# Will this change to a Trainium2 kernel pass its check?

The kernel runs 3 model parts in a row (sdxl, openelm, qwen317) on the 8 cores of one Trainium2 chip. It is written with Tile and Bass and kept as a source tree under src/, which a build step joins into one file. The check builds it, runs it in the instruction-level simulator with the race detector on, and compares the outputs with a reference. The source before the change passes.

## The change

~~~diff
--- a/src/openelm/hand_over.py
+++ b/src/openelm/hand_over.py
@@ -1,4 +1,3 @@
-from src.common.kernel import Act
 from src.common.order import section
 from src.common.outputs import to_rank_zero
 from src.openelm import qkv
--- a/src/qwen317/ffn.py
+++ b/src/qwen317/ffn.py
@@ -1,7 +1,7 @@
 from src.common.arena import BF16
 from src.common.banks import Banks
 from src.common.consts import vec
-from src.common.exchange import ALL, all_gather, send
+from src.common.exchange import all_gather, send
 from src.common.kernel import Act, Alu
 from src.common.matmul import accumulate, gated
 from src.common.order import section
--- a/src/sdxl/ln1.py
+++ b/src/sdxl/ln1.py
@@ -3,24 +3,17 @@
 from src.common.kernel import Act, Alu
 from src.common.warm import warm
 from src.sdxl.config import EPS
-def stats_dve(s, x, st, bn):
+def stats(s, x, st, bn):
     dve = s.dve
     for i in range(4):
         n = dve.did(dve.eng.bn_stats(out=bn[:, i, :], in_=x[:, 320 * i:320 * i + 320]))
     dve.wait(dve, n)
     return dve.did(dve.eng.bn_aggr(out=st[:, 0:2], in_=bn))
-def stats_act(s, x, st, junk):
-    act = s.act
-    act.wait(act, act.did(act.eng.activation(junk[:, :], x[:, :], Act.Copy, accum_out=st[:, 2:3])))
-    act.wait(act, act.did(act.eng.activation(st[:, 0:1], st[:, 2:3], Act.Copy, scale=-1.0 / 1280)))
-    return act.did(act.eng.activation(junk[:, :], x[:, :], Act.Square, bias=st[:, 0:1], accum_out=st[:, 1:2]))
-def normalize(s, x, xn, st, by_act, n):
-    act, dve = s.act, s.dve
-    r = st[:, 3:4]
-    act.wait(act if by_act else dve, n)
-    act.wait(act, act.did(act.eng.activation(r, st[:, 1:2], Act.Ln, scale=1.0 / 1280 if by_act else 1.0, bias=s.k.eps[EPS])))
-    dve.wait(act, act.did(act.eng.activation(r, r, Act.Exp, scale=-0.5)))
-    return dve.did(dve.eng.tensor_scalar(out=xn[:, :], in0=x[:, :], scalar1=st[:, 0:1], scalar2=r, op0=Alu.add if by_act else Alu.subtract, op1=Alu.mult))
+def rstd(s, st, n):
+    act, r = s.act, st[:, 2:3]
+    act.wait(s.dve, n)
+    act.wait(act, act.did(act.eng.activation(r, st[:, 1:2], Act.Ln, bias=s.k.eps[EPS])))
+    return act.did(act.eng.activation(r, r, Act.Exp, scale=-0.5))
 def turn(s, normed):
     k, t, pe, act, dve = s.k, s.k.t, s.pe, s.act, s.dve
     banks = t.banks("ln1", "turned")
@@ -43,14 +36,17 @@
             ready[kk] = dve, dve.did(dve.eng.tensor_scalar(out=out, in0=src, scalar1=g, scalar2=b, op0=Alu.mult, op1=Alu.add))
     return {kk: ready[kk] for kk in (4, 0, 5, 6, 1, 7, 2, 8, 3, 9)}
 def run(s):
-    t, st = s.k.t, s.k.t["st1"]
+    t, st, dve = s.k.t, s.k.t["st1"], s.dve
     s.act.eng.preload_act_table_set("natural_log_exp_and_others")
     copy = turn_vectors(s, 0, t.bank("ln1", "vectors"))
     warm(s, 10, "ln1")
-    a = stats_dve(s, t["x0"], st[:, 0:4], st[:, 16:40].rearrange("p (a b) -> p a b", b=6))
-    b = stats_act(s, t["x1"], st[:, 4:8], t["junk"])
-    normed = [normalize(s, t["x0"], t["xn0"], st[:, 0:4], False, a)]
-    s.dve.wait(s.dve, copy())
-    normed.append(normalize(s, t["x1"], t["xn1"], st[:, 4:8], True, b))
+    found = [rstd(s, st[:, 4 * j:4 * j + 4], stats(s, t[f"x{j}"], st[:, 4 * j:4 * j + 4], st[:, 8 + 24 * j:32 + 24 * j].rearrange("p (a b) -> p a b", b=6)))
+             for j in range(2)]
+    normed = []
+    for j in range(2):
+        dve.wait(s.act, found[j])
+        normed.append(dve.did(dve.eng.tensor_scalar(out=t[f"xn{j}"][:, :], in0=t[f"x{j}"][:, :], scalar1=st[:, 4 * j:4 * j + 1],
+                                                    scalar2=st[:, 4 * j + 2:4 * j + 3], op0=Alu.subtract, op1=Alu.mult)))
+    dve.wait(dve, copy())
     return turn(s, normed)
 
--- a/src/sdxl/plan.py
+++ b/src/sdxl/plan.py
@@ -38,7 +38,6 @@
     ("y0R", 166912, [128, 8, 640], BF16, "s_ffn", "e_ffn"),
     *((f"x{j}", 156672 + 2560 * j, [128, 1280], BF16, "setup", "s_self") for j in range(2)),
     *((f"xn{j}", 161792 + 2560 * j, [128, 1280], BF16, "s_self", "s_self") for j in range(2)),
-    ("junk", 146432, [128, 1280], BF16, "s_self", "s_self"),
     ("st1", 132608, [128, 64], F32, "s_self", "s_self"),
     ("st2", 132864, [128, 30], F32, "s_self", "s_self"),
     ("hT", 177152, [128, 10, 256], BF16, "s_self", "s_self"),
--- a/src/sdxl/qkv.py
+++ b/src/sdxl/qkv.py
@@ -30,7 +30,7 @@
             cols = slice(128 * i, 128 * i + m)
             project("q", i, m, HALF, lambda kk: t["s_wq"][:, kk, cols], hT, (dve, act)[i % 2], t["qT"][0:m, i, :], SCALE)
         s.finished(s.pe, "s_wq", "s_wk", "s_wv", "hT", "xn0", "xn1", "ident", "vstage0")
-        s.finished(act, "qT", "hT", "junk", "st1", "vecs0", "epsc", "x1", *k.pair)
+        s.finished(act, "qT", "hT", "st1", "vecs0", "epsc", *k.pair)
         s.finished(dve, "qT", "hT", "st1", "vecs0", "x0", "x1", "xn0", "xn1", *k.pair)
 def exchange(k):
     t = k.t
~~~

## Review

The diff rewrites the statistics of src/sdxl/ln1.py so that both rows use the vector engine, and moves the wait on copy() behind both normalizations. Which engine does copy() use, what does turn() read, and what order do the lines of this file set between them before the change?

~~~text
$ cat -n src/sdxl/ln1.py | sed -n '1,60p'
1	from src.common.arena import BF16
2	from src.common.consts import turn_vectors, vec
3	from src.common.kernel import Act, Alu
4	from src.common.warm import warm
5	from src.sdxl.config import EPS
6	def stats_dve(s, x, st, bn):
7	    dve = s.dve
8	    for i in range(4):
9	        n = dve.did(dve.eng.bn_stats(out=bn[:, i, :], in_=x[:, 320 * i:320 * i + 320]))
10	    dve.wait(dve, n)
11	    return dve.did(dve.eng.bn_aggr(out=st[:, 0:2], in_=bn))
12	def stats_act(s, x, st, junk):
13	    act = s.act
14	    act.wait(act, act.did(act.eng.activation(junk[:, :], x[:, :], Act.Copy, accum_out=st[:, 2:3])))
15	    act.wait(act, act.did(act.eng.activation(st[:, 0:1], st[:, 2:3], Act.Copy, scale=-1.0 / 1280)))
16	    return act.did(act.eng.activation(junk[:, :], x[:, :], Act.Square, bias=st[:, 0:1], accum_out=st[:, 1:2]))
17	def normalize(s, x, xn, st, by_act, n):
18	    act, dve = s.act, s.dve
19	    r = st[:, 3:4]
20	    act.wait(act if by_act else dve, n)
21	    act.wait(act, act.did(act.eng.activation(r, st[:, 1:2], Act.Ln, scale=1.0 / 1280 if by_act else 1.0, bias=s.k.eps[EPS])))
22	    dve.wait(act, act.did(act.eng.activation(r, r, Act.Exp, scale=-0.5)))
23	    return dve.did(dve.eng.tensor_scalar(out=xn[:, :], in0=x[:, :], scalar1=st[:, 0:1], scalar2=r, op0=Alu.add if by_act else Alu.subtract, op1=Alu.mult))
24	def turn(s, normed):
25	    k, t, pe, act, dve = s.k, s.k.t, s.pe, s.act, s.dve
26	    banks = t.banks("ln1", "turned")
27	    views = [b.bitcast(BF16).rearrange("p (k n) -> p k n", k=4) for b in banks]
28	    turned, ready = {}, {}
29	    for j in range(2):
30	        pe.wait(dve, normed[j])
31	        for kk in range(10):
32	            inst = pe.eng.transpose(views[kk // 4][:, kk % 4, 128 * j:128 * j + 128], t[f"xn{j}"][:, 256 * (kk // 2) + kk % 2:256 * (kk // 2) + 256:2], t["ident"][:, :])
33	            if kk % 4 == 3 or kk == 9:
34	                turned[kk // 4] = pe.did(inst)
35	    for kk in range(10):
36	        out, src = t["hT"][:, kk, :], views[kk // 4][:, kk % 4, :]
37	        g, b = (vec(k, name, 5 * (kk % 2) + kk // 2) for name in ("sdxl_g_a", "sdxl_b_a"))
38	        if kk < 4:
39	            act.wait(pe, turned[kk // 4])
40	            ready[kk] = act, act.did(act.eng.activation(out, src, Act.Identity, bias=b, scale=g))
41	        else:
42	            dve.wait(pe, turned[kk // 4])
43	            ready[kk] = dve, dve.did(dve.eng.tensor_scalar(out=out, in0=src, scalar1=g, scalar2=b, op0=Alu.mult, op1=Alu.add))
44	    return {kk: ready[kk] for kk in (4, 0, 5, 6, 1, 7, 2, 8, 3, 9)}
45	def run(s):
46	    t, st = s.k.t, s.k.t["st1"]
47	    s.act.eng.preload_act_table_set("natural_log_exp_and_others")
48	    copy = turn_vectors(s, 0, t.bank("ln1", "vectors"))
49	    warm(s, 10, "ln1")
50	    a = stats_dve(s, t["x0"], st[:, 0:4], st[:, 16:40].rearrange("p (a b) -> p a b", b=6))
51	    b = stats_act(s, t["x1"], st[:, 4:8], t["junk"])
52	    normed = [normalize(s, t["x0"], t["xn0"], st[:, 0:4], False, a)]
53	    s.dve.wait(s.dve, copy())
54	    normed.append(normalize(s, t["x1"], t["xn1"], st[:, 4:8], True, b))
55	    return turn(s, normed)
~~~

Those lines show copy() called between the two normalizations before the change, and the diff moves it behind both, while turn() uses vec() on the scalar engine (kk 0 to 3) behind a wait on the tensor engine; the body of copy() was not shown. Where are turn_vectors, vec and the tile vecs0, named in src/sdxl/qkv.py of the diff, defined and used?

~~~text
$ grep -rnE 'turn_vectors|vecs0|def vec\b|vecs\{|vstage' src
src/sdxl/rows.py:1:from src.common.consts import turn_vectors
src/sdxl/rows.py:17:        copy = turn_vectors(s, 1, t.bank("rows", "vectors"))
src/sdxl/rows.py:33:                                          "cvR", "cP", "cPT", "cmT", "c_xn", "f_xn", "stl", "vstage1")), *k.pair)
src/sdxl/qkv.py:32:        s.finished(s.pe, "s_wq", "s_wk", "s_wv", "hT", "xn0", "xn1", "ident", "vstage0")
src/sdxl/qkv.py:33:        s.finished(act, "qT", "hT", "junk", "st1", "vecs0", "epsc", "x1", *k.pair)
src/sdxl/qkv.py:34:        s.finished(dve, "qT", "hT", "st1", "vecs0", "x0", "x1", "xn0", "xn1", *k.pair)
src/sdxl/ln1.py:2:from src.common.consts import turn_vectors, vec
src/sdxl/ln1.py:48:    copy = turn_vectors(s, 0, t.bank("ln1", "vectors"))
src/common/consts.py:16:    ("vecs0", 131584, [128, 20], F32, "s_self", "s_self"),
src/common/consts.py:18:    ("vstage0", 209152, [5, 512], BF16, "setup", "s_self"),
src/common/consts.py:19:    ("vstage1", 206080, [5, 1536], BF16, "setup", "s_rows"),
src/common/consts.py:62:    out, stage = [], k.t[f"vstage{group}"]
src/common/consts.py:67:def turn_vectors(s, group, bank):
src/common/consts.py:73:            inst = s.pe.eng.transpose(ps[:, 8 * last:8 * last + rows], t[f"vstage{group}"][0:rows, a + i:a + width:tiles], t["ident"][0:rows, 0:rows])
src/common/consts.py:82:            n = s.dve.did(s.dve.eng.tensor_copy(t[f"vecs{group}"][:, b:b + rows * tiles].rearrange("p (i n) -> p i n", n=rows), src))
src/common/consts.py:86:def vec(k, name, i=0, n=1):
src/common/consts.py:89:    return k.t[f"vecs{group}"][:, col + i:col + i + n]
~~~

The grep pointed to turn_vectors at src/common/consts.py:67 and vec at line 86, with a copy on the vector engine at line 82. What does copy() return, what does it wait on, and does vec() or turn_vectors() add any wait for the reader of vecs0?

~~~text
$ cat -n src/common/consts.py | sed -n '36,92p'
36	    pool.did(pool.eng.memset(t["mixS"][:], 0.0))
37	    lanes = t["lanes2"]
38	    n = pool.did(pool.eng.memset(lanes[:], 1.0))
39	    for sign, base in ((1, 0), (-1, 63)):
40	        pool.wait(pool, n)
41	        n = pool.did(pool.eng.affine_select(out=lanes[:], in_=lanes[:], pattern=[[sign, 128]], compare_op=Alu.is_ge, fill=0.0, base=base, channel_multiplier=-64 * sign))
42	    s.finished(pool, identf, t["ident"], t["epsc"], t["mixS"], lanes)
43	def make_pairs(s):
44	    t, pool = s.k.t, s.pool
45	    identf, pair2, pair4 = t["identf"], t["pair2"], t["pair4"]
46	    do = lambda inst: pool.wait(pool, pool.did(inst))
47	    do(pool.eng.tensor_tensor(out=pair2[:, 0:64], in0=identf[:, 0:64], in1=identf[:, 64:128], op=Alu.add))
48	    do(pool.eng.tensor_tensor(out=pair4[:, 0:32], in0=pair2[:, 0:32], in1=pair2[:, 32:64], op=Alu.add))
49	    do(pool.eng.tensor_scalar(out=pair2[:, 0:64], in0=pair2[:, 0:64], scalar1=0.5, scalar2=None, op0=Alu.mult))
50	    pool.did(pool.eng.tensor_copy(pair2[:, 64:128], pair2[:, 0:64]))
51	    for q in range(1, 4):
52	        pool.did(pool.eng.tensor_copy(pair4[:, 32 * q:32 * q + 32], pair4[:, 0:32]))
53	    s.finished(pool, identf, pair2, pair4)
54	def make_orders(s):
55	    t, pool = s.k.t, s.pool
56	    identf = t["identf"]
57	    pool.did(pool.eng.tensor_copy(t["permS"][:, :].rearrange("p (c m t) -> p c m t", c=2, m=4), identf[:, :].rearrange("p (m c t) -> p c m t", m=4, c=2)))
58	    pool.did(pool.eng.tensor_copy(t["permE"][:, :].rearrange("p (q m t) -> p q m t", q=4, m=2), identf[:, :].rearrange("p (m q t) -> p q m t", m=2, q=4)))
59	    pool.did(pool.eng.tensor_copy(t["pickQ"][:, :].rearrange("p (q t) -> p q t", q=4), identf[:, :].rearrange("p (q e) -> p q e", q=4)[:, :, 0:16]))
60	    s.finished(pool, identf, t["permS"], t["permE"], t["pickQ"])
61	def small_loads(k, group):
62	    out, stage = [], k.t[f"vstage{group}"]
63	    for name, (a, _) in places(group).items():
64	        _, rows, width, _ = VECTORS[name]
65	        out.append((stage, stage[0:rows, a:a + width], k.ins[name].rearrange("(r n) -> r n", r=rows)))
66	    return out
67	def turn_vectors(s, group, bank):
68	    t, ps, last = s.k.t, bank.bitcast(BF16), 0
69	    for name, (a, b) in places(group).items():
70	        _, rows, width, tiles = VECTORS[name]
71	        for i in range(tiles):
72	            col = b + rows * i
73	            inst = s.pe.eng.transpose(ps[:, 8 * last:8 * last + rows], t[f"vstage{group}"][0:rows, a + i:a + width:tiles], t["ident"][0:rows, 0:rows])
74	            last += 1
75	    m = s.pe.did(inst)
76	    def copy():
77	        s.dve.wait(s.pe, m)
78	        n, last = 0, 0
79	        for name, (a, b) in places(group).items():
80	            _, rows, width, tiles = VECTORS[name]
81	            src = ps[:, 8 * last:8 * (last + tiles)].rearrange("p (i n) -> p i n", n=8)[:, :, 0:rows]
82	            n = s.dve.did(s.dve.eng.tensor_copy(t[f"vecs{group}"][:, b:b + rows * tiles].rearrange("p (i n) -> p i n", n=rows), src))
83	            last += tiles
84	        return n
85	    return copy
86	def vec(k, name, i=0, n=1):
87	    group = VECTORS[name][0]
88	    col = places(group)[name][1]
89	    return k.t[f"vecs{group}"][:, col + i:col + i + n]
~~~

The last result placed the copy into vecs0 on the vector engine at src/common/consts.py:82, and the diff leans on did and wait to order it. Where are did, wait and finished defined, so that the meaning of a count and of a repeated wait can be read?

~~~text
$ grep -rnE 'def (did|wait|finished|section|preload|__enter__|__exit__)\b|race|known|seen' src/common
src/common/order.py:8:        self.n, self.seen = 0, {}
src/common/order.py:9:    def did(self, inst):
src/common/order.py:13:    def wait(self, lane, n=None):
src/common/order.py:15:        if self.seen.get(lane.name, 0) < n:
src/common/order.py:17:            self.seen[lane.name] = n
src/common/order.py:35:    def finished(self, lane, *tensors):
src/common/order.py:41:def section(k, name):
~~~

The first lines show copy() waiting for the transposes at line 77 and returning a vector-engine count, with no wait added by vec(); the grep pointed to src/common/order.py:8-41. Do did and wait use one semaphore per engine, and could a section or a skipped wait cover the scalar engine's read of vecs0?

~~~text
$ cat -n src/common/order.py | sed -n '1,60p'
1	from contextlib import contextmanager
2	from concourse import mybir
3	class Lane:
4	    def __init__(self, name, eng, sem):
5	        self.name, self.eng, self.sem = name, eng, sem
6	        self.start()
7	    def start(self):
8	        self.n, self.seen = 0, {}
9	    def did(self, inst):
10	        inst.then_inc(self.sem, 1)
11	        self.n += 1
12	        return self.n
13	    def wait(self, lane, n=None):
14	        n = lane.n if n is None else n
15	        if self.seen.get(lane.name, 0) < n:
16	            self.eng.wait_ge(lane.sem, n)
17	            self.seen[lane.name] = n
18	    def copy(self, out, src, scale=None):
19	        if self.name == "act":
20	            return self.did(self.eng.copy(out, src) if scale is None else self.eng.activation(out, src, mybir.ActivationFunctionType.Copy, scale=scale))
21	        if scale is None:
22	            return self.did(self.eng.tensor_copy(out, src))
23	        return self.did(self.eng.tensor_scalar(out=out, in0=src, scalar1=scale, scalar2=None, op0=mybir.AluOpType.mult))
24	    def take(self, pe, n, out, src, scale=None):
25	        self.wait(pe, n)
26	        return self.copy(out, src, scale)
27	class Section:
28	    def __init__(self, k, done):
29	        self.k, self.done, self.last = k, done, []
30	        self.pe, self.act, self.dve, self.pool = (k.lanes[n] for n in ("pe", "act", "dve", "pool"))
31	        for lane in k.lanes.values():
32	            lane.start()
33	    def ready(self, lane, n, *tensors):
34	        self.done.setdefault((lane.sem, n), []).extend(t[:] for t in tensors)
35	    def finished(self, lane, *tensors):
36	        self.last.append((lane, [self.k.t[t] if isinstance(t, str) else t for t in tensors]))
37	    def close(self):
38	        for lane, tensors in self.last:
39	            self.ready(lane, lane.n, *tensors)
40	@contextmanager
41	def section(k, name):
42	    done = {}
43	    with k.tc.tile_critical(name=name, done=done):
44	        s = Section(k, done)
45	        yield s
46	        s.close()
~~~

Those lines show one count per engine, and a wait is skipped where the engine has itself already seen that count; nothing in Lane or Section adds an order for the scalar engine. The read of vecs0 behind turned[0] therefore stays open. How do the libraries detect and report a race and an unwritten read?

~~~text
$ grep -rnE '[Rr]ace.?detect|data race|[Uu]ninit|unwritten|happens.?before|vector.?clock' docs
(library or docs, not printed)
~~~

The documentation gives a rule in docs/trainium-docs/memories/02-psum.md:206, that it is a conflict when two engines reach the same bank and quadrant of PSUM with no order between them; how an unwritten SBUF read is reported was not shown. Open hazards are vecs0 read early by the scalar engine, PSUM banks, and the removed tile junk. Where are the ln1 banks and remaining junk users?

~~~text
$ grep -rnE '"ln1"|"junk"|"st1"|"s_self"|sdxl_g_a|sdxl_b_a' src
src/main.py:8:STEPS = ["setup", "s_self", "s_ckv", "s_mix", "s_oproj", "s_cq", "s_rows", "s_ag", "s_ffn", "s_rs", "e_in", "e_kv", "e_attn", "e_ag", "e_ffn", "e_rs",
src/sdxl/plan.py:3:    "ln1": [("turned", (0, 1, 2), ()), ("vectors", (7,), ()), ("spare", (6,), ())],
src/sdxl/plan.py:15:    ("s_wq", 0, [128, 10, 320], BF16, "setup", "s_self"),
src/sdxl/plan.py:16:    ("s_wk", 6400, [128, 10, 320], BF16, "setup", "s_self"),
src/sdxl/plan.py:17:    ("s_wv", 12800, [128, 10, 320], BF16, "setup", "s_self"),
src/sdxl/plan.py:39:    *((f"x{j}", 156672 + 2560 * j, [128, 1280], BF16, "setup", "s_self") for j in range(2)),
src/sdxl/plan.py:40:    *((f"xn{j}", 161792 + 2560 * j, [128, 1280], BF16, "s_self", "s_self") for j in range(2)),
src/sdxl/plan.py:41:    ("junk", 146432, [128, 1280], BF16, "s_self", "s_self"),
src/sdxl/plan.py:42:    ("st1", 132608, [128, 64], F32, "s_self", "s_self"),
src/sdxl/plan.py:43:    ("st2", 132864, [128, 30], F32, "s_self", "s_self"),
src/sdxl/plan.py:44:    ("hT", 177152, [128, 10, 256], BF16, "s_self", "s_self"),
src/sdxl/plan.py:45:    ("qT", 187392, [128, 3, 256], BF16, "s_self", "s_self"),
src/sdxl/plan.py:46:    ("kTo", 188928, [128, 3, 256], BF16, "s_self", "s_self"),
src/sdxl/plan.py:47:    ("kTr", 190464, [128, 3, 256], BF16, "s_self", "s_self"),
src/sdxl/plan.py:48:    ("vo", 192000, [128, 2, 320], BF16, "s_self", "s_self"),
src/sdxl/plan.py:49:    ("vr", 193280, [128, 2, 320], BF16, "s_self", "s_self"),
src/sdxl/plan.py:50:    ("P", 194560, [128, 4, 512], BF16, "s_self", "s_self"),
src/sdxl/plan.py:51:    ("PT", 198656, [128, 2, 4, 256], BF16, "s_self", "s_self"),
src/sdxl/qkv.py:33:        s.finished(act, "qT", "hT", "junk", "st1", "vecs0", "epsc", "x1", *k.pair)
src/sdxl/qkv.py:34:        s.finished(dve, "qT", "hT", "st1", "vecs0", "x0", "x1", "xn0", "xn1", *k.pair)
src/sdxl/ln1.py:26:    banks = t.banks("ln1", "turned")
src/sdxl/ln1.py:37:        g, b = (vec(k, name, 5 * (kk % 2) + kk // 2) for name in ("sdxl_g_a", "sdxl_b_a"))
src/sdxl/ln1.py:46:    t, st = s.k.t, s.k.t["st1"]
src/sdxl/ln1.py:48:    copy = turn_vectors(s, 0, t.bank("ln1", "vectors"))
src/sdxl/ln1.py:49:    warm(s, 10, "ln1")
src/sdxl/ln1.py:51:    b = stats_act(s, t["x1"], st[:, 4:8], t["junk"])
src/common/consts.py:3:VECTORS = {"sdxl_g_a": (0, 5, 256, 2), "sdxl_b_a": (0, 5, 256, 2), "sdxl_b_gate": (1, 5, 128, 1), "sdxl_b_up": (1, 5, 128, 1),
src/common/consts.py:16:    ("vecs0", 131584, [128, 20], F32, "s_self", "s_self"),
src/common/consts.py:18:    ("vstage0", 209152, [5, 512], BF16, "setup", "s_self"),
~~~

The plan puts turned in banks 0 to 2 and vectors in bank 7 (src/sdxl/plan.py:3), so no bank is shared between them, and the grep shows junk at ln1.py:51, plan.py:41 and qkv.py:33 in src. Which library text tells whether an unordered write and read is flagged by order or by time?

~~~text
$ grep -rnE '[Rr]ace|[Uu]ninit|unwritten' lib/concourse
(library or docs, not printed)
~~~

The grep of lib/concourse listed mostly lines with the word trace and did not show how a conflict is judged; lib/concourse/bass.py:1412 shows race detection on by default in the constructor of Bass. Which documentation lines state whether race detection follows semaphores rather than time?

~~~text
$ grep -rnE 'detect_race_conditions|RaceCondition|race detector (flags|reports|checks|raises|orders|sees)|never written|reads? of (bytes|SBUF|memory)|finds? (every|a) race' docs
(library or docs, not printed)
~~~

No printed line settled whether an order gap is judged by semaphores alone, but the grep pointed to docs/trainium-docs/engines/02-vector-engine.md:354, by which the race detector reports a hang of two vector instructions that this page defines. Could the new back-to-back order of bn_aggr, bn_stats and tensor_scalar from the diff meet that condition?

~~~text
$ cat -n docs/trainium-docs/engines/02-vector-engine.md | sed -n '318,358p'
(library or docs, not printed)
~~~

Among the conditions of that page's hang is a first instruction that takes two tensors from SBUF whose start quadrants differ; the bn_stats, bn_aggr and tensor_scalar calls of the diff have one tensor input each, pointer scalars aside, so no hang is shown. The vector engine's reads of bn_aggr's output follow it through found. Does the code around src/sdxl/qkv.py:30-34 in the diff put any scalar-engine wait before ln1's run?

~~~text
$ cat -n src/sdxl/qkv.py | sed -n '1,36p'
1	from src.common.exchange import to_sibling
2	from src.common.matmul import accumulate
3	from src.common.order import section
4	from src.common.warm import warm
5	from src.sdxl import ln1
6	from src.sdxl.config import HALF, HEADS, SCALE, SLOTS
7	def run(k):
8	    t = k.t
9	    with section(k, "qkv") as s:
10	        act, dve, pool = s.act, s.dve, s.pool
11	        s.finished(pool, "kTo")
12	        pool.did(pool.eng.memset(t["kTo"][64:128, 2, :], 0.0))
13	        ready = ln1.run(s)
14	        warm(s, 2, "qkv")
15	        hT = lambda kk: t["hT"][:, kk, :]
16	        def project(what, i, m, n, lhs, rhs, lane, out, scale=None):
17	            ps = t.bank("qkv", what, i)[0:m, 0:n]
18	            lane.take(s.pe, accumulate(s, ps, lhs, rhs, ready, ready=ready), out, ps, scale)
19	        for i, m in enumerate(SLOTS):
20	            cols = slice(128 * i, 128 * i + m)
21	            project("k", i, m, HALF, lambda kk: t["s_wk"][:, kk, cols], hT, (act, dve)[i % 2], t["kTo"][0:m, i, :])
22	        s.ready(act, act.n, t["kTo"])
23	        s.ready(dve, dve.n, t["kTo"])
24	        for j in range(2):
25	            project("v", j, 128, 64 * HEADS, lambda kk: t["hT"][:, kk, 128 * j:128 * j + 128], lambda kk: t["s_wv"][:, kk, :],
26	                    (dve, act)[j], t["vo"][:, j, :])
27	        s.ready(act, act.n, t["vo"])
28	        s.ready(dve, dve.n, t["vo"])
29	        for i, m in enumerate(SLOTS):
30	            cols = slice(128 * i, 128 * i + m)
31	            project("q", i, m, HALF, lambda kk: t["s_wq"][:, kk, cols], hT, (dve, act)[i % 2], t["qT"][0:m, i, :], SCALE)
32	        s.finished(s.pe, "s_wq", "s_wk", "s_wv", "hT", "xn0", "xn1", "ident", "vstage0")
33	        s.finished(act, "qT", "hT", "junk", "st1", "vecs0", "epsc", "x1", *k.pair)
34	        s.finished(dve, "qT", "hT", "st1", "vecs0", "x0", "x1", "xn0", "xn1", *k.pair)
35	def exchange(k):
36	    t = k.t
~~~

Line 13 runs ln1 with no earlier scalar-engine wait in the section, and line 14 calls warm on "qkv" straight after turn(), where the tensor engine has no wait behind copy(). Which bank does warm write for "qkv", and is it bank 7, still read by copy()?

~~~text
$ grep -rnE '^    "qkv":|def warm|spare|eng\.matmul\(' src
src/sdxl/cross_kv.py:36:            inst = pe.eng.matmul(ps, t["memT"][:, kk, :], t["s_wckv"][:, :, kk, :], start=kk == 0, stop=kk == 15)
src/sdxl/cross.py:76:                inst = pe.eng.matmul(mp[64 * p:64 * p + 64, lo + b, :], cv[:, 128 * i + 64 * p:128 * i + 64 * p + 64], t["cPT"][:, i, 64 * p:64 * p + 64], start=True, stop=True)
src/sdxl/cross.py:88:                inst = pe.eng.matmul(ps[rows, b, :], t["cqT"][rows, b0 + b, :], t["ckT"][rows, b0 + b, :], start=True, stop=True)
src/sdxl/attn.py:23:            inst = s.pe.eng.matmul(ps[:, 256 * half:256 * half + 256], t["qT"][rows, i, 128 * j:128 * j + 128], keys[rows, i, :], start=True, stop=True)
src/sdxl/attn.py:55:                inst = s.pe.eng.matmul(mp[p:p + 64, :], v[:, 64 * hd:64 * hd + 64], t["PT"][:, hd % 2, kt, :], start=kt == 0, stop=kt == 3)
src/sdxl/plan.py:3:    "ln1": [("turned", (0, 1, 2), ()), ("vectors", (7,), ()), ("spare", (6,), ())],
src/sdxl/plan.py:4:    "qkv": [("spare", (6,), ()), ("k", (4, 5, 6), ("spare",)), ("v", (7, 0), ()), ("q", (1, 2, 3), ())],
src/sdxl/plan.py:5:    "attn": [("scores", (0, 1), ()), ("turned", (2, 3), ()), ("mixed", (4, 5, 6), ()), ("spare", (7,), ())],
src/sdxl/plan.py:7:    "rows": [("sums", (0, 1), ()), ("small", (2,), ()), ("turned", (3,), ()), ("vectors", (7,), ()), ("spare", (6,), ())],
src/sdxl/plan.py:9:              ("turned", (4, 5, 3), ("queries",)), ("spare", (7,), ("keys_turned",)),
src/sdxl/plan.py:10:              ("mixed", (6, 7), ("keys_turned", "queries_turned", "spare")), ("next", (0, 1), ("scores",))],
src/sdxl/plan.py:11:    "ffn": [("spare", (7,), ()), ("ring", tuple(range(8)), ("spare",))],
src/sdxl/plan.py:12:    "sum": [("sums", (6, 7), ()), ("spare", (4,), ())],
src/qwen317/plan.py:4:    "q_ffn": [("gated", (0, 1, 2, 3), ()), ("turned", (4, 5), ()), ("spare", (7,), ()), ("ring", (6, 7, 0, 1), ("gated", "spare"))],
src/qwen317/plan.py:5:    "q_sum": [("sums", (2, 3), ()), ("spare", (4,), ())],
src/qwen317/ffn.py:31:                inst = pe.eng.matmul(ps[:, 0:HALF], t["q_hT"][:, i, :], t[w][:, i, cols], start=i == 0, stop=i == KT - 1)
src/qwen317/ffn.py:77:            pe.eng.matmul(p[0:64, b, 0:256], t["pickQ"][:, :], t["resid"][:, 256 * b:256 * b + 256], start=True, stop=False)
src/qwen317/ffn.py:81:                inst = pe.eng.matmul(p[0:64, b, 0:256], t["ident"][0:64, 0:64], t["q_rsR"][:, r, 256 * b:256 * b + 256], start=False, stop=r == 7)
src/common/quarter.py:5:        inst = s.pe.eng.matmul(ps[32 * q:32 * q + 32, a:a + n], s.k.t["ident"][:, lanes[lane]], y[:, f:f + n], start=True, stop=True)
src/common/quarter.py:13:    act.wait(pe, pe.did(pe.eng.matmul(small[:, 0:1], k.t["pair4"][:, :], ss, start=True, stop=True)))
src/common/warm.py:1:def warm(s, n, stage):
src/common/warm.py:4:    bank = s.k.t.bank(stage, "spare")
src/common/warm.py:6:        s.pe.eng.matmul(bank, ident[:, :], moving, start=True, stop=True)
src/common/fold.py:8:        s.pe.eng.matmul(pair[:, b, 0:320], ident[:, :], resid[:, 320 * b:320 * b + 320], start=True, stop=False)
src/common/fold.py:12:        inst = s.pe.eng.matmul(pair[:, b, 0:320], s.k.t["lanes2"][:, :], row[:, 320 * b:320 * b + 320], start=alone, stop=alone)
src/common/fold.py:20:                inst = pe.eng.matmul(pair[64 * c:64 * c + 64, b, 0:320], lhs(i), w(i)[:, col:col + 320],
src/common/fold.py:34:    m = pe.did(pe.eng.matmul(small[:, 0:2], k.t["pair2"][:, :], mom, start=True, stop=True))
src/common/matmul.py:7:        inst = s.pe.eng.matmul(ps, lhs(i), rhs(i), start=first and i == steps[0], stop=last and i == steps[-1])
src/openelm/attn.py:14:        pe.eng.matmul(ps, t["e_qT"][:, j, :], t["kvR"][0:64, j, :], start=True, stop=False)
src/openelm/attn.py:15:        scored.append(pe.did(pe.eng.matmul(ps, t["ident"][:, :], t["e_mask"][:, :], start=False, stop=True)))
src/openelm/attn.py:37:                inst = pe.eng.matmul(pm[64 * pp:64 * pp + 64, j], t["e_v"][:, j, kt, :], rhs, start=kt == 0, stop=kt == 1)
src/openelm/attn.py:41:    pe.eng.matmul(p, t["identf"][:, :], t["resid"][:, 0:384], start=True, stop=False)
src/openelm/attn.py:45:            inst = pe.eng.matmul(p[32 * q:32 * q + 32, :], t["e_mT"][:, i, :], t["e_wo"][:, i, 384 * q:384 * q + 384], start=False, stop=i == 5)
src/openelm/plan.py:5:    "e_attn": [("scores", (0, 1, 2), ()), ("turned", (3, 4, 5), ()), ("values", (6,), ()), ("spare", (7,), ()), ("mixed", (7,), ("spare",)),
src/openelm/plan.py:7:    "e_ffn": [("spare", (7,), ()), ("ring", tuple(range(8)), ("spare",))],
src/openelm/plan.py:8:    "e_sum": [("sums", (0,), ()), ("spare", (4,), ())],
src/openelm/ffn.py:45:    pe.eng.matmul(p, t["identf"][:, :], t["resid"][:, 0:384], start=True, stop=False)
src/openelm/qkv.py:14:            pe.eng.matmul(p[rows, 0, 0:256], t["e_hT"][:, i, :], w[:, 256 * h:256 * h + 256], start=i == 0, stop=i == 11)
src/openelm/qkv.py:17:            inst = pe.eng.matmul(p[rows, 1, 0:128], t["e_hT"][:, i, :], kv[:, :, 64 * h:64 * h + 64], start=i == 0, stop=i == 11)
~~~

The last result gives spare as bank 6 for both ln1 and qkv (src/sdxl/plan.py:3-4), so warm does not touch bank 7, where copy() reads. The scalar-engine read of vecs0 remains without an order behind copy(), and the library text did not show how it is reported. Does the check report a data race there?

## Verdict

1. The change gives both rows' statistics to DVE, drops junk and moves `dve.wait(dve, copy())` from between the two normalizations to behind both.
2. copy() writes vecs0 on DVE (consts.py:76-84). Old ln1.py:53 put it before the second normalization. PE waited for normed[1] (line 30) and ACT for turned (line 39), so ACT's reads of vecs0 at line 40 were covered in turn.
3. Now normed[1] carries a DVE count lower than the copies' counts. PE's wait for it no longer covers them. ACT's last DVE wait is the one in rstd, earlier still. vec() adds no wait (consts.py:86-89), nor do Lane and Section (order.py:9-37). ACT's four activations, kk 0 to 3, can read vecs0 while DVE writes it: this fires.
4. DVE's own reads, kk 4 to 9, follow its wait on copy(): closed. Its reads of the statistics follow found[j], which follows bn_aggr: closed.
5. PSUM: turned is banks 0-2, vectors 7, spare 6 (plan.py:3-4). Bank 7 comes back as v, after the k products, which take ready counts later than copy() (qkv.py:16-26): closed.
6. junk had no other user in src; st1 reaches column 56 of 64: closed.
7. ACT may instead meet unwritten bytes; DVE issues the copies directly behind normed[1], while ACT awaits further transposes, so a data race is likelier than a bad read.

Forecast: data race.

## The check

~~~text
tile_stack_sdxl_openelm_qwen317.py: 40 modules, 1567 lines
E   concourse.bass_interp.WorkerRaceCondition: Worker process crashed during simulation: 1 (exit code 1), 2 (exit code 1), 3 (exit code 1), 4 (exit code 1), 5 (exit code 1), 6 (exit code 1), 7 (exit code 1), 8 (exit code 1)
E   Worker 1 raised bass_rust.RaceCondition: Single-core race (core 0)
E   READ(timed_kernel/vecs0_104) without proper synchronization with prior op WRITE(timed_kernel/vecs0_104) which is DVE instruction #14, but this READ is only synchronized with DVE instructions through #12.
E   Prior Instruction I-337 : DVE TensorCopy out=[dt.float32@timed_kernel/vecs0_104_set+10:[[20, 128], [1, 10]]] in=[dt.bfloat16@pair3_set+1040:[[2048, 128], [8, 2], [1, 5]]]  update:S[lane_dve]++1 layer=timed_kernel
E   Current Instruction I-362 : ACT Activation wait:S[lane_pe]>=5 out=[dt.bfloat16@timed_kernel/hT_141_set:[[2560, 128], [1, 256]]] in=[dt.bfloat16@pair0_set:[[2048, 128], [1, 256]], dt.float32@timed_kernel/vecs0_104_set+10:[[20, 128], [1, 1]], dt.float32@timed_kernel/vecs0_104_set:[[20, 128], [1, 1]], 0] func=ActivationFunctionType.Identity  update:S[lane_act]++1 layer=timed_kernel
E   Prior WRITE AP: PhysicalAccessPattern(ap=[[20, 128], [1, 10]], offset=10, dtype=dt.float32, dynamic_ap_info=None, memref='timed_kernel/vecs0_104', memsetref='timed_kernel/vecs0_104_set', shape_register=None, bass_ap=None)
E   Current READ AP: PhysicalAccessPattern(ap=[[20, 128], [1, 1]], offset=10, dtype=dt.float32, dynamic_ap_info=None, memref='timed_kernel/vecs0_104', memsetref='timed_kernel/vecs0_104_set', shape_register=None, bass_ap=None)
E   Shadow view of prior WRITE:65
E   Shadow view of current READ:108
E   Prior Instruction Traceback:
E     File "test_sim_stack_sdxl_openelm_qwen317.py", line 1161, in test_tile_stack_sdxl_openelm_qwen317
E       _rtest()
E     File "test_sim_stack_sdxl_openelm_qwen317.py", line 867, in test_tile_stack_sdxl_openelm_qwen317
E       _ret = tile_stack_sdxl_openelm_qwen317_kernel(tc, ins, outs)
E     File "src/main.py:32, in tile_stack_sdxl_openelm_qwen317_kernel
E       sdxl_qkv__run(k)
E     File "src/sdxl/qkv.py:13, in sdxl_qkv__run
E       ready = sdxl_ln1__run(s)
E     File "src/sdxl/ln1.py:50, in sdxl_ln1__run
E       dve.wait(dve, copy())
E     File "src/common/consts.py:82, in copy
E       n = s.dve.did(s.dve.eng.tensor_copy(t[f"vecs{group}"][:, b:b + rows * tiles].rearrange("p (i n) -> p i n", n=rows), src))
E   Current Instruction Traceback:
E     File "test_sim_stack_sdxl_openelm_qwen317.py", line 1161, in test_tile_stack_sdxl_openelm_qwen317
E       _rtest()
E     File "test_sim_stack_sdxl_openelm_qwen317.py", line 867, in test_tile_stack_sdxl_openelm_qwen317
E       _ret = tile_stack_sdxl_openelm_qwen317_kernel(tc, ins, outs)
E     File "src/main.py:32, in tile_stack_sdxl_openelm_qwen317_kernel
E       sdxl_qkv__run(k)
E     File "src/sdxl/qkv.py:13, in sdxl_qkv__run
E       ready = sdxl_ln1__run(s)
E     File "src/sdxl/ln1.py:51, in sdxl_ln1__run
E       return sdxl_ln1__turn(s, normed)
E     File "src/sdxl/ln1.py:33, in sdxl_ln1__turn
E       ready[kk] = act, act.did(act.eng.activation(out, src, common_kernel__Act.Identity, bias=b, scale=g))
E   caused by RuntimeError: in instruction I-362: OpDebugInfo(OpDebugInfoData { op_name: None, tensorizer_id: None, filename: Some("tile_stack_sdxl_openelm_qwen317.py"), lineno: Some(1302), bass_funcname: Some("sdxl_ln1__turn"), kernel_name: Some("test_tile_stack_sdxl_openelm_qwen317:timed_kernel"), 
E   (The other workers' errors are in this exception's `raised`, and on stderr.)
1 failed
~~~

## Finding the cause

The result answers yes: ACT instruction I-362 reads vecs0 at src/sdxl/ln1.py:33 while synchronized through DVE instruction 12, and the write at src/common/consts.py:82 is DVE instruction 14. How do the changed lines of src/sdxl/ln1.py run, and where can copy() stand ahead of the last normalization?

~~~text
$ cat -n src/sdxl/ln1.py | sed -n '6,52p'
6	def stats(s, x, st, bn):
7	    dve = s.dve
8	    for i in range(4):
9	        n = dve.did(dve.eng.bn_stats(out=bn[:, i, :], in_=x[:, 320 * i:320 * i + 320]))
10	    dve.wait(dve, n)
11	    return dve.did(dve.eng.bn_aggr(out=st[:, 0:2], in_=bn))
12	def rstd(s, st, n):
13	    act, r = s.act, st[:, 2:3]
14	    act.wait(s.dve, n)
15	    act.wait(act, act.did(act.eng.activation(r, st[:, 1:2], Act.Ln, bias=s.k.eps[EPS])))
16	    return act.did(act.eng.activation(r, r, Act.Exp, scale=-0.5))
17	def turn(s, normed):
18	    k, t, pe, act, dve = s.k, s.k.t, s.pe, s.act, s.dve
19	    banks = t.banks("ln1", "turned")
20	    views = [b.bitcast(BF16).rearrange("p (k n) -> p k n", k=4) for b in banks]
21	    turned, ready = {}, {}
22	    for j in range(2):
23	        pe.wait(dve, normed[j])
24	        for kk in range(10):
25	            inst = pe.eng.transpose(views[kk // 4][:, kk % 4, 128 * j:128 * j + 128], t[f"xn{j}"][:, 256 * (kk // 2) + kk % 2:256 * (kk // 2) + 256:2], t["ident"][:, :])
26	            if kk % 4 == 3 or kk == 9:
27	                turned[kk // 4] = pe.did(inst)
28	    for kk in range(10):
29	        out, src = t["hT"][:, kk, :], views[kk // 4][:, kk % 4, :]
30	        g, b = (vec(k, name, 5 * (kk % 2) + kk // 2) for name in ("sdxl_g_a", "sdxl_b_a"))
31	        if kk < 4:
32	            act.wait(pe, turned[kk // 4])
33	            ready[kk] = act, act.did(act.eng.activation(out, src, Act.Identity, bias=b, scale=g))
34	        else:
35	            dve.wait(pe, turned[kk // 4])
36	            ready[kk] = dve, dve.did(dve.eng.tensor_scalar(out=out, in0=src, scalar1=g, scalar2=b, op0=Alu.mult, op1=Alu.add))
37	    return {kk: ready[kk] for kk in (4, 0, 5, 6, 1, 7, 2, 8, 3, 9)}
38	def run(s):
39	    t, st, dve = s.k.t, s.k.t["st1"], s.dve
40	    s.act.eng.preload_act_table_set("natural_log_exp_and_others")
41	    copy = turn_vectors(s, 0, t.bank("ln1", "vectors"))
42	    warm(s, 10, "ln1")
43	    found = [rstd(s, st[:, 4 * j:4 * j + 4], stats(s, t[f"x{j}"], st[:, 4 * j:4 * j + 4], st[:, 8 + 24 * j:32 + 24 * j].rearrange("p (a b) -> p a b", b=6)))
44	             for j in range(2)]
45	    normed = []
46	    for j in range(2):
47	        dve.wait(s.act, found[j])
48	        normed.append(dve.did(dve.eng.tensor_scalar(out=t[f"xn{j}"][:, :], in0=t[f"x{j}"][:, :], scalar1=st[:, 4 * j:4 * j + 1],
49	                                                    scalar2=st[:, 4 * j + 2:4 * j + 3], op0=Alu.subtract, op1=Alu.mult)))
50	    dve.wait(dve, copy())
51	    return turn(s, normed)
~~~

The lines show DVE counts 1-10 for the two stats calls (five each), 11 and 12 for the normalizations, 13 and 14 for copy(), so turn() waits through 12. Inside the loop, at j equal to 1, copy() can run ahead of the second normalization. Does that placement order the vecs0 reads and pass the check?

The message names vecs0: ACT activation I-362 (src/sdxl/ln1.py:33) reads it while synchronized with DVE through 12, and DVE instruction 14, the second tensor_copy of copy() (src/common/consts.py:82), writes it. Each stats call makes five DVE increments (lines 8-11), so the normalizations at line 48 take counts 11 and 12, and the two copies take 13 and 14. PE waits for normed[1], which is 12 (line 23); ACT waits only for PE count 5 (line 32) and inherits 12. The DVE wait at line 50 holds DVE alone. The change set this off by moving `dve.wait(dve, copy())` behind both normalizations, where formerly the second normalization came after that wait and passed its order on to PE and ACT.

~~~diff
--- a/src/sdxl/ln1.py
+++ b/src/sdxl/ln1.py
@@ -44,9 +44,10 @@
              for j in range(2)]
     normed = []
     for j in range(2):
+        if j == 1:
+            dve.wait(dve, copy())
         dve.wait(s.act, found[j])
         normed.append(dve.did(dve.eng.tensor_scalar(out=t[f"xn{j}"][:, :], in0=t[f"x{j}"][:, :], scalar1=st[:, 4 * j:4 * j + 1],
                                                     scalar2=st[:, 4 * j + 2:4 * j + 3], op0=Alu.subtract, op1=Alu.mult)))
-    dve.wait(dve, copy())
     return turn(s, normed)
 
~~~

The check likely passes: the copies take DVE counts 12 and 13, DVE waits for 13 before the second normalization at 14, PE waits for 14, and ACT's wait on PE count 5 then covers both writes of vecs0. Both rows keep their statistics on DVE and junk stays removed.

~~~text
tile_stack_sdxl_openelm_qwen317.py: 40 modules, 1568 lines
Relative error of output 0 in the simulator: 4.839e-03
Relative error of output 1 in the simulator: 6.199e-03
Relative error of output 2 in the simulator: 7.310e-03
1 passed
~~~

The fix was run again with one part left out at a time (lines of the changed kernel):
- src/sdxl/ln1.py:47: needed; without it: E   concourse.bass_interp.WorkerFailure: Worker process crashed during simulation: 1 (exit code 1), 2 (exit code 1), 3 (exit code 1), 4 (exit code 1), 5 (exit code 1), 6 (exit code 1), 7 (exit code 1)
- src/sdxl/ln1.py:50: needed; without it: E   concourse.bass_interp.WorkerRaceCondition: Worker process crashed during simulation: 1 (exit code 1), 2 (exit code 1), 3 (exit code 1), 4 (exit code 1), 5 (exit code 1), 6 (exit code 1), 7 (exit c

## Why

In src/sdxl/ln1.py, ACT reads vecs0 in turn() behind a wait on PE's count, and PE waits for the DVE count of the second normalization. The change moved copy(), whose two DVE instructions write vecs0 (src/common/consts.py:82), behind that normalization, which then had count 12 and the copies 13 and 14. The run raised RaceCondition: ACT's read was synchronized through DVE instruction 12, while instruction 14 wrote vecs0. With copy() and its DVE wait ahead of the second normalization the check passed; the runs do not separate that wait from the place of the copies.

In these runs, ACT's reads of vecs0 held where the copies and DVE's wait for them stood only ahead of the second normalization, whose count PE waits for, and raced where they stood only behind it.

Read before the verdict: src/sdxl/ln1.py:1-60, src/common/consts.py:36-92, src/common/order.py:1-60, docs/trainium-docs/engines/02-vector-engine.md:318-358, src/sdxl/qkv.py:1-36.
